# Will this change to a Trainium2 kernel pass its check?

The kernel runs 3 model parts in a row (siglip, confl, internlm) on the 8 cores of one Trainium2 chip. It is written with Tile and Bass and kept as a source tree under src/, which a build step joins into one file. The check builds it, runs it in the instruction-level simulator with the race detector on, and compares the outputs with a reference. The source before the change passes.

## The change

~~~diff
--- a/src/common/plan.py
+++ b/src/common/plan.py
@@ -31,10 +31,12 @@
     yield chain(67776, 86272, ("hI", [128, 8, 128], BF), ("it1", [128, 384], F), ("it2", [128, 384], F), ("rot", [128, 384], F), ("vN", [128, 128], BF),
                 ("snew", [128, 2], F), ("qb", [128, 256], BF), ("qI", [128, 128, 2], BF), ("sT", [128, 256], F), ("im", [128, 4], F), ("isum", [128, 8], F),
                 ("iP", [128, 2, 128], F), ("iPb", [128, 2, 128], BF), ("idiag", [128, 2, 128], BF), ("iPT", [128, 128, 2], BF), ("mixI", [128, 256], BF))
-    yield chain(86272, 119936, ("sw_qkv", [128, 3, 9, 144], BF), ("sw_o", [72, 2, 1152], BF), ("sw_up", [128, 9, 538], BF), ("sw_down", [128, 5, 1152], BF))
-    yield chain(86272, 119936, ("vC", [128, 128, 128], BF))
-    yield chain(119936, 167040, ("cw_f1up", [128, 8, 512], BF), ("cw_f1down", [128, 4, 1024], BF), ("cw_qkv", [128, 3, 8, 128], BF), ("cw_o", [128, 1, 1024], BF),
+    yield chain(94880, 128480, ("sw_qkv", [128, 3, 9, 144], BF), ("sw_o", [72, 2, 1152], BF), ("sw_up", [128, 9, 538], BF), ("sw_down", [128, 5, 1152], BF))
+    yield chain(86272, 102656, ("vC0", [128, 64, 128], BF))
+    yield chain(102656, 110848, ("iw_o", [128, 2, 2048], BF))
+    yield chain(112096, 128480, ("vC1", [128, 64, 128], BF))
+    yield chain(128480, 175584, ("cw_f1up", [128, 8, 512], BF), ("cw_f1down", [128, 4, 1024], BF), ("cw_qkv", [128, 3, 8, 128], BF), ("cw_o", [128, 1, 1024], BF),
                 ("cw_pw1", [128, 2, 8, 128], BF), ("cw_pw2", [128, 1, 1024], BF), ("cw_f2up", [128, 8, 512], BF), ("cw_f2down", [128, 4, 1024], BF))
-    yield chain(119936, 144512, ("iw_qkv", [128, 16, 512], BF), ("iw_o", [128, 2, 2048], BF))
-    yield chain(167040, SLAB, ("kTc", [128, 128, 128], BF), ("kst", [128, 2, 16, 128], BF), ("ics", [128, 2, 64], BF))
+    yield chain(128480, 144864, ("iw_qkv", [128, 16, 512], BF))
+    yield chain(175584, SLAB, ("kTc", [128, 128, 128], BF), ("ics", [128, 2, 64], BF))
 
--- a/src/common/sems.py
+++ b/src/common/sems.py
@@ -1,11 +1,11 @@
 LOCAL = """up_pe up_act dn_pe dn_act dn_dve
 at_s at_m at_e at_p at_t at_c at_v at_x
-con_pool con_dve con_rows fin fin2 res_in vec_in2 n1_dve n1_pe n1_evd n1_act qk_pe qk_dve qk_act v_pe v_act v_dve res_pe res_act
+con_pool con_dve con_rows fin fin1 fin2 res_in vec_in2 n1_dve n1_pe n1_evd n1_act qk_pe qk_dve qk_act v_pe v_act v_dve res_pe res_act
 vec_in cst_dve cst_pool vec_pe vec_dve rot_pe rot_dve rot_act tab_pe tab_dve
 glu_pe glu_act glu_dve cv_pe cv_dve cv_tr cv_act
-sent kt_pe kt_act il_pe il_dve il_act fold_dve il_fold fold_pe fold_pool hand_pe y_dve""".split()
+sent kt_pe kt_act il_pe il_dve il_act fold_dve il_fold fold_pe fold_w hand_pe y_dve""".split()
 HALVES = ["own_pe", "own_dve"]
-REMOTE = ["gat0", "gat1", "sct0", "sct1", "conv", "yout", "last", "free"]
+REMOTE = ["gat0", "gat1", "sct0", "sct1", "conv", "yout0", "yout1", "last", "free"]
 class Sems:
     def __init__(self, tc):
         for n in LOCAL:
--- /dev/null
+++ b/src/common/warm.py
@@ -0,0 +1,4 @@
+def warm(nc, a, n, bank):
+    for _ in range(n):
+        nc.tensor.matmul(a.f32(bank), a["ident"][:, :], a["noise"][:, :], start=True, stop=True, skip_group_check=True)
+
--- a/src/internlm/keys.py
+++ b/src/internlm/keys.py
@@ -1,14 +1,14 @@
 from src.internlm import plan
 GROUP = 8
 def chunk(nc, a, s, stream, c, banks):
-    t, st = nc.tensor, a["kst"][:, c % 2, :, :]
+    t = nc.tensor
     t.wait_ge(*stream.at(plan.KEYS + c))
     for i in range(2):
         ps, n = a.b16(banks[i]), 2 * c + i
         if n > 1:
             t.wait_ge(s.kt_act, n - 1)
         for b in range(GROUP):
-            x = t.transpose(ps[:, b * 128 : b * 128 + 128], st[:, GROUP * i + b, :], a["ident"][:, :])
+            x = t.transpose(ps[:, b * 128 : b * 128 + 128], a["kTc"][:, GROUP * n + b, :], a["ident"][:, :])
         x.then_inc(s.kt_pe, 1)
         nc.scalar.wait_ge(s.kt_pe, n + 1)
         nc.scalar.copy(a["kTc"][:, GROUP * n : GROUP * n + GROUP, :].rearrange("p b s -> p (b s)"), ps).then_inc(s.kt_act, 1)
--- a/src/internlm/mix.py
+++ b/src/internlm/mix.py
@@ -8,9 +8,10 @@
     t.matmul(ps, a["vN"][:, :], a["idiag"][:, :, :].rearrange("p g b -> p (g b)"), start=True, stop=False, skip_group_check=True)
     t.wait_ge(s.il_dve, 7)
     for b in range(B):
-        if b % plan.VB == 0:
-            t.wait_ge(*stream.at(plan.VALS + b // plan.VB))
-        x = t.matmul(out[:, b, :], a["vC"][:, b, :], a["iPT"][:, b, :], start=False, stop=b == B - 1, skip_group_check=True)
+        part, c = b // 64, b % 64
+        if c % plan.VB == 0:
+            t.wait_ge(*stream.at((plan.VALS2 if part else plan.VALS) + c // plan.VB))
+        x = t.matmul(out[:, b, :], a[f"vC{part}"][:, c, :], a["iPT"][:, b, :], start=False, stop=b == B - 1, skip_group_check=True)
     x.then_inc(s.il_pe, 1)
     nc.vector.wait_ge(s.il_pe, 7)
     nc.vector.tensor_copy(a["mixI"][:, :], ps).then_inc(s.il_dve, 1)
--- a/src/internlm/plan.py
+++ b/src/internlm/plan.py
@@ -1,20 +1,21 @@
 KEYS = 32
 VALS = KEYS + 8
-W = VALS + 4
-WO, ICOS, ISIN = range(W + 6, W + 9)
+W = VALS + 2
+VALS2 = W + 6
+WO, ICOS, ISIN = range(VALS2 + 2, VALS2 + 5)
 KB, VB = 16, 32
 def vectors(vec, ins):
     for i in range(2):
         vec.columns(f"ilm_g{i}", ins["internlm_g_a"][1024 * i : 1024 * i + 1024])
-def keys(nc, a, s, stream, ins, c):
-    if c > 1:
-        nc.sync.wait_ge(s.kt_pe, 2 * (c - 1))
+def keys(nc, a, stream, ins):
     src = ins["internlm_k_past"].rearrange("b k s e -> s (b k) e")
-    stream.load(nc.sync, KEYS + c, a["kst"][:, c % 2, :, :], src[:, KB * c : KB * c + KB, :])
-def values(nc, a, stream, ins):
+    for c in range(8):
+        stream.load(nc.sync, KEYS + c, a["kTc"][:, KB * c : KB * c + KB, :], src[:, KB * c : KB * c + KB, :])
+def values(nc, a, stream, ins, part):
     src = ins["internlm_v_past"].rearrange("b k s e -> s (b k) e")
-    for c in range(4):
-        stream.load(nc.sync, VALS + c, a["vC"][:, VB * c : VB * c + VB, :], src[:, VB * c : VB * c + VB, :])
+    for c in range(2):
+        lo = 64 * part + VB * c
+        stream.load(nc.sync, (VALS2 if part else VALS) + c, a[f"vC{part}"][:, VB * c : VB * c + VB, :], src[:, lo : lo + VB, :])
 def weights(nc, a, stream, ins):
     lo, i = 0, W
     for n in ("w_q", "w_k", "w_v"):
--- a/src/internlm/qkv.py
+++ b/src/internlm/qkv.py
@@ -6,12 +6,12 @@
 ALU = mybir.AluOpType
 AX = mybir.AxisListType
 def fold(nc, a, s, stream, gains):
-    p = nc.gpsimd
+    v = nc.vector
     for i in range(6):
-        p.wait_ge(*stream.at(plan.W + i))
+        v.wait_ge(*stream.at(plan.W + i))
     for c in range(K):
         w = a["iw_qkv"][:, c, :]
-        x = p.tensor_scalar(w, w, gains(c // 8)[:, c % 8 : c % 8 + 1], None, ALU.mult)
+        x = v.tensor_scalar(w, w, gains(c // 8)[:, c % 8 : c % 8 + 1], None, ALU.mult)
     x.then_inc(s.il_fold, 1)
 def project(nc, a, s, arrived, hook):
     t, v, hI = nc.tensor, nc.vector, a["hI"]
--- a/src/schedule.py
+++ b/src/schedule.py
@@ -13,8 +13,9 @@
 from src.siglip import layer as siglip
 from src.siglip import plan as splan
 BF = mybir.dt.bfloat16
-LATER = ("y2", "mixI")
-LAST = "vN idiag iPT vC mixI iw_o part0 recv0 perm y1_1 sel y2"
+TAIL = "hI it1 it2 rot vN snew qb qI sT im isum iP iPb idiag iPT hall1 ident ident32 ics iw_qkv kTc xown recv0 sel selg brow st mv tot nw gout gsum eps y1_0 y1_1"
+LAST = "vN idiag iPT vC0 vC1 mixI iw_o part0 recv0 perm y1_1 sel y2"
+LATER = "y2 mixI y1_0 hI it1 it2 rot vN snew qb qI sT im isum iP iPb idiag iPT".split()
 def prologue(nc, a, s, stream, ins, vs, vc):
     splan.vectors(vs, ins)
     splan.load(nc, a, stream, ins)
@@ -28,23 +29,16 @@
     iplan.vectors(vc, ins)
     vc.close()
     cplan.load(nc, a, stream, ins, pid)
-    nc.tensor.wait_ge(s.con_dve, 1)
-    nc.tensor.wait_ge(s.vec_in, 16 * len(vs.loads))
-    g = vs.col["g_m"]
-    vectors.finish(nc, a, vs, a["colS"], a["rowS"], a["vecS"], 7, (s.vec_in, 16 * len(vs.loads)), (s.vec_pe, 0), (s.vec_dve, 0), ((g, g + 9),))
-    nc.scalar.wait_ge(s.vec_dve, 1)
-    nc.vector.wait_ge(s.vec_dve, 1)
-def later_loads(nc, a, s, stream, ins, vc):
     nc.sync.wait_ge(s.con_rows, 2)
     vectors.load(nc.sync, vc, a["colC"], a["rowC"], s.vec_in2)
-    for c in range(8):
-        iplan.keys(nc, a, s, stream, ins, c)
-        if c == 2:
-            nc.sync.wait_ge(s.dn_pe, 24)
-            iplan.values(nc, a, stream, ins)
-            nc.sync.wait_ge(s.dn_pe, 32)
-            iplan.weights(nc, a, stream, ins)
-    nc.sync.wait_ge(s.dn_pe, 40)
+    iplan.keys(nc, a, stream, ins)
+    nc.tensor.wait_ge(s.con_dve, 1)
+def later_loads(nc, a, s, stream, ins):
+    nc.sync.wait_ge(s.v_pe, 4)
+    iplan.values(nc, a, stream, ins, 0)
+    nc.sync.wait_ge(s.gat[1], 48)
+    iplan.weights(nc, a, stream, ins)
+    iplan.values(nc, a, stream, ins, 1)
     iplan.last(nc, a, stream, ins)
 def blocks(nc, a, s, stream, vs, vc, full):
     S, C = (lambda n: a["vecS"][:, vs.col[n] :]), (lambda n: a["vecC"][:, vc.col[n] :])
@@ -54,7 +48,13 @@
     got = lambda h, k, row, factor: chain.collect(nc, a, s, h, k, cplan.ROW[row][1], factor, stream.at(cplan.ROW[row][0]))
     take = lambda h: chain.handover(nc, a, s, h, 1, 288, stream.at(splan.BD))
     go = lambda h, k, n: chain.settle(nc, a, s, h, k, C(f"g_{n}"), C(f"b_{n}"))
-    siglip.start(nc, a, s, stream, raw("b_a"), raw("g_a"), S("b_q"))
+    loaded, g = (s.vec_in, 16 * len(vs.loads)), vs.col["g_m"]
+    def finish():
+        vectors.finish(nc, a, vs, a["colS"], a["rowS"], a["vecS"], 7, loaded, (s.vec_pe, 0), (s.vec_dve, 0), ((g, g + 9),))
+        nc.scalar.wait_ge(s.vec_dve, 1)
+        nc.vector.wait_ge(s.vec_dve, 1)
+        nc.tensor.wait_ge(s.vec_dve, 1)
+    siglip.start(nc, a, s, stream, loaded, raw("b_a"), raw("g_a"), S("b_q"), finish)
     siglip.mixes(nc, a, s, stream)
     gains = [(vc.col[n], vc.col[n] + 8) for n in cplan.GAINS + ("ilm_g0", "ilm_g1")] + [(vc.col["g_dw"], vc.col["g_dw"] + 1)]
     vectors.finish(nc, a, vc, a["colC"], a["rowC"], a["vecC"], 4, (s.vec_in2, 16 * len(vc.loads)), (s.vec_pe, 1), (s.vec_dve, 1), gains)
@@ -64,11 +64,12 @@
         key(h)
         siglip.collect(nc, a, s, stream, h)
         siglip.spread(nc, a, s, h, S("g_m"), S("b_m"))
+    key(2)
     up_bias = a["vecS"][:, vs.col["b_up"] : vs.col["b_up"] + 4], S("b_up_t")
     siglip.up(nc, a, s, stream, 0, up_bias)
     tables.expand(nc, a, s, stream, C("taps"))
     siglip.down(nc, a, s, stream, 0)
-    nc.tensor.wait_ge(s.kt_act, 4)
+    nc.tensor.wait_ge(s.kt_act, 6)
     tables.turn(nc, a, s, stream)
     siglip.up(nc, a, s, stream, 1, up_bias)
     take(0)
@@ -85,22 +86,23 @@
     got(1, 2, "b_f1down", 0.5)
     go(1, 2, "a")
     cqkv.rotate(nc, a, s, 0)
-    for h in range(2):
-        outputs.send(nc, s, full[0], a[f"y0_{h}"][:, :], h, s.yout)
     cqkv.project(nc, a, s, stream, 1, 3, 32, C1)
     cqkv.rotate(nc, a, s, 1)
+    nc.gpsimd.wait_ge(s.gat[1], 48)
+    for h in range(2):
+        outputs.send(nc, s, full[0], a[f"y0_{h}"][:, :], h, s.yout0)
     attn.run(nc, a, s, stream, 8, 4, 32, {})
     for h in range(2):
-        key(2 + h)
+        key(3 + h)
         got(h, 3, "b_o", 1.0)
         go(h, 3, "c")
-    key(4)
     nc.tensor.wait_ge(s.dn_act, 20)
     nc.tensor.wait_ge(s.dn_dve, 20)
     for h in range(2):
         conv.glu(nc, a, s, stream, h, 4, C1)
     nc.tensor.wait_ge(s.kt_act, 10)
     conv.taps(nc, a, s)
+    iqkv.fold(nc, a, s, stream, lambda t: C(f"ilm_g{t}"))
     conv.norm(nc, a, s, C1)
     for h in range(2):
         conv.project(nc, a, s, stream, h, 40 + 4 * h)
@@ -110,25 +112,27 @@
         got(h, 4, "b_pw2", 1.0)
         go(h, 4, "f2")
     key(7)
-    iqkv.fold(nc, a, s, stream, lambda t: C(f"ilm_g{t}"))
     up2 = lambda j, h: ff.up(nc, a, s, stream, h, "f2", 18 + 4 * j, 5, C("b_f2up"), cplan.F2UP)
     down2 = lambda j, h, *hooks: ff.down(nc, a, s, stream, h, "f2", 18 + 4 * j, 48 + 4 * j, cplan.F2DOWN, hooks)
     up2(0, 1)
     down2(0, 1)
     up2(1, 0)
     got(1, 5, "b_f2down", 0.5)
-    def finish():
+    def last_norm():
         chain.mean(nc, a, s, 1, 5)
         chain.final(nc, a, s, 1, 5)
-    down2(1, 0, finish)
+    down2(1, 0, last_norm)
     spread.run(nc, a, s, 3, 11)
-    iqkv.project(nc, a, s, 6, lambda: got(0, 5, "b_f2down", 0.5))
+    nc.gpsimd.wait_ge(s.gat[1], 96)
+def tail(nc, a, s, stream, full):
+    got = lambda: chain.collect(nc, a, s, 0, 5, cplan.ROW["b_f2down"][1], 0.5, stream.at(cplan.B_F2))
+    outputs.send(nc, s, full[1], a["y1_1"][:, :], 1, s.yout1)
+    iqkv.project(nc, a, s, 6, got)
     chain.mean(nc, a, s, 0, 5)
     iqkv.rotate(nc, a, s, stream)
     chain.final(nc, a, s, 0, 5)
-    for j, h in enumerate((1, 0)):
-        nc.gpsimd.wait_ge(s.y_dve, 3 + j)
-        outputs.send(nc, s, full[1], a[f"y1_{h}"][:, :], h, s.yout)
+    nc.gpsimd.wait_ge(s.y_dve, 4)
+    outputs.send(nc, s, full[1], a["y1_0"][:, :], 0, s.yout1)
     scores.cached(nc, a, s)
     scores.softmax(nc, a, s)
 def run(tc, ins, outs):
@@ -140,15 +144,19 @@
     s, stream = Sems(tc), Stream(tc)
     vs, vc = vectors.Vectors(), vectors.Vectors()
     full = [nc.dram_tensor(f"full{i}", list(o.shape), BF) for i, o in enumerate(outs)]
-    with tc.tile_critical(name="layers", done={(s.fin, 1): a.listed(None, range(8), LATER) + [full[0][:, :], full[1][:, :]]}):
+    with tc.tile_critical(name="blocks", done={(s.fin, 1): a.listed(None, range(8), LATER) + [full[0][:, :]]}):
         prologue(nc, a, s, stream, ins, vs, vc)
-        later_loads(nc, a, s, stream, ins, vc)
+        later_loads(nc, a, s, stream, ins)
         blocks(nc, a, s, stream, vs, vc, full)
-        nc.sync.wait_ge(s.il_dve, 7)
-        nc.sync.wait_ge(s.y_dve, 4)
-        nc.sync.wait_ge(s.yout, 16 * 16)
+        for sem, n in ((s.gat[1], 96), (s.y_dve, 3), (s.yout0, 16 * 8), (s.il_dve, 1), (s.dn_act, 28), (s.dn_dve, 28), (s.up_act, 26), stream.at(iplan.ISIN)):
+            nc.sync.wait_ge(sem, n)
         nc.sync.nop().then_inc(s.fin, 1)
     outputs.store(nc.sync, outs[0], full[0])
+    with tc.tile_critical(name="tail", done={(s.fin1, 1): a.listed(TAIL, (0, 1, 2, 3, 4, 5)) + [full[1][:, :]]}):
+        tail(nc, a, s, stream, full)
+        for sem, n in ((s.il_dve, 7), (s.yout1, 16 * 8)):
+            nc.sync.wait_ge(sem, n)
+        nc.sync.nop().then_inc(s.fin1, 1)
     outputs.store(nc.sync, outs[1], full[1])
     with tc.tile_critical(name="last", done={(s.fin2, 1): a.listed(LAST, (0, 1, 2, 3, 5, 6)) + [full[2][:, :]]}):
         mix.values(nc, a, s, stream)
--- a/src/siglip/layer.py
+++ b/src/siglip/layer.py
@@ -4,18 +4,23 @@
 from src.siglip.config import D, DH, FF, K, W
 ACT = mybir.ActivationFunctionType
 O_PIECES = 12
-def start(nc, a, s, stream, bias, gain, rows):
-    qkv.fold(nc, a, s, stream, bias, gain)
+def start(nc, a, s, stream, loaded, bias, gain, rows, finish):
+    nc.tensor.wait_ge(*loaded)
+    qkv.fold(nc, a, s, stream, bias)
     entry.residual(nc, a, s)
     for pair in range(2):
         for j in range(2):
             entry.statistics(nc, a, 2 * pair + j, stream.at(plan.X0 + 2 * pair + j))
         entry.normalize(nc, a, s, pair)
         if pair == 0:
-            qkv.biases(nc, a, s, rows)
+            nc.vector.wait_ge(*loaded)
+            qkv.scale(nc, a, s, gain)
         for j in range(2):
             entry.turn(nc, a, s, 2 * pair + j)
             entry.keep(nc, a, s, 2 * pair + j)
+        if pair == 0:
+            finish()
+            qkv.biases(nc, a, s, rows)
         qkv.keys(nc, a, s, pair)
     qkv.keep(nc, a, s)
     qkv.values(nc, a, s)
--- a/src/siglip/qkv.py
+++ b/src/siglip/qkv.py
@@ -4,7 +4,7 @@
 ALU = mybir.AluOpType
 ACT = mybir.ActivationFunctionType
 BANKS = (4, 7, 5, 6)
-def fold(nc, a, s, stream, bias, gain):
+def fold(nc, a, s, stream, bias):
     t, w, ps = nc.tensor, a["sw_qkv"], a.f32(4, 6)
     for i in range(3):
         t.wait_ge(*stream.at(plan.WQ + i))
@@ -13,9 +13,11 @@
             for c in range(K):
                 x = t.matmul(out, w[:, i, c, hd * DH : hd * DH + DH], bias[:, c : c + 1], start=c == 0, stop=c == K - 1, skip_group_check=True)
         x.then_inc(s.fold_pe, 1)
-        nc.gpsimd.wait_ge(s.fold_pe, i + 1)
-        g = gain.unsqueeze(2).broadcast_to([128, K, QKV])
-        nc.gpsimd.tensor_tensor(w[:, i, :, :], w[:, i, :, :], g, ALU.mult).then_inc(s.fold_pool, 1)
+def scale(nc, a, s, gain):
+    w = a["sw_qkv"]
+    for i in range(3):
+        nc.vector.wait_ge(s.fold_pe, i + 1)
+        nc.vector.tensor_tensor(w[:, i, :, :], w[:, i, :, :], gain.unsqueeze(2).broadcast_to([128, K, QKV]), ALU.mult).then_inc(s.fold_w, 1)
 def biases(nc, a, s, rows):
     nc.vector.wait_ge(s.fold_pe, 3)
     nc.vector.tensor_tensor(a["qkvb"][0:DH, :], a.f32(4, 6)[0:DH, :], rows[0:DH, 0:6], ALU.add).then_inc(s.fold_dve, 1)
@@ -28,7 +30,7 @@
         t.wait_ge(s.res_act, 2)
     for g in range(4):
         i, hd = g // 2, g % 2
-        t.wait_ge(s.fold_pool, i + 1)
+        t.wait_ge(s.fold_w, i + 1)
         ps = a.f32(BANKS[g])[0:DH, h * 256 : h * 256 + 256]
         for c in range(K):
             x = t.matmul(ps, w[:, i, c, hd * DH : hd * DH + DH], h1[:, c, h * 256 : h * 256 + 256], start=c == 0, stop=c == K - 1, skip_group_check=True)
@@ -45,7 +47,7 @@
             nc.vector.tensor_scalar(a["qT"][0:DH, hd, :], ps, b, SCALE, ALU.add, ALU.mult).then_inc(s.qk_dve, 1)
 def values(nc, a, s):
     t, h1, w = nc.tensor, a["h1"], a["sw_qkv"]
-    t.wait_ge(s.fold_pool, 3)
+    t.wait_ge(s.fold_w, 3)
     for u in range(4):
         ps = a.f32(u, QKV)
         for c in range(K):
~~~

## Review

The diff moves slab offsets in src/common/plan.py and splits the layers section of src/schedule.py into blocks and tail. From the first hunk: which tiles share bytes in the slab, and how are chain, listed and the slab size defined?

~~~text
$ cat -n src/common/plan.py | sed -n '1,80p'
1	from concourse import mybir
2	BF, F = mybir.dt.bfloat16, mybir.dt.float32
3	SLAB = 208896
4	def chain(o, end, *items):
5	    out = {}
6	    for name, shape, dtype in items:
7	        n = 4 if dtype == F else 2
8	        for s in shape[1:]:
9	            n *= s
10	        out[name] = (o, shape, dtype)
11	        o += -(-n // 32) * 32
12	    assert o <= end, (items[0][0], o, end)
13	    return out
14	def tables():
15	    yield chain(0, 2176, ("ident", [128, 128], BF), ("sel", [128, 2, 32], BF), ("gsum", [128, 128], F), ("selg", [4, 128], BF), ("perm", [128, 128], BF),
16	                ("fold", [128, 32], F), ("ident32", [128, 128], F), ("eps", [128, 4], F))
17	    yield chain(2176, 11072, ("colS", [128, 48], BF), ("colC", [128, 96], BF), ("rowS", [128, 128], BF), ("rowC", [128, 128], BF), ("vecS", [128, 64], F), ("vecC", [128, 128], F),
18	                ("brow", [4, 8, 288], BF), ("gout", [128, 2, 256], F), ("qkvb", [128, 6], F))
19	    yield chain(11072, 22528, ("xown", [128, 2, 288], F), ("xn0", [128, 288], BF), ("xn1", [128, 288], BF), ("tmp0", [128, 288], F), ("tmp1", [128, 288], F),
20	                ("xt0", [128, 288], BF), ("xt1", [128, 288], BF), ("hsend0", [128, 288], BF), ("hsend1", [128, 288], BF), ("st", [128, 2, 6], F),
21	                ("mv", [128, 2, 2], F), ("tot", [128, 2, 4], F), ("nw", [128, 2, 2, 4], F), ("y0_0", [128, 288], BF), ("y0_1", [128, 288], BF), ("y1_0", [128, 256], BF), ("y1_1", [128, 256], BF), ("y2", [128, 256], BF))
22	    yield chain(22528, 55296, ("hall0", [128, 8, 288], BF), ("hall1", [128, 8, 288], BF), ("part0", [128, 2, 1152], BF), ("part1", [128, 2, 1152], BF),
23	                ("recv0", [128, 2, 1152], BF), ("recv1", [128, 2, 1152], BF), ("hid0", [128, 5, 256], BF), ("hid1", [128, 5, 256], BF))
24	    yield chain(22528, 50176, ("h1", [128, 9, 512], BF), ("xnat", [128, 4, 1152], BF), ("xn1_0", [128, 1152], BF), ("xn1_1", [128, 1152], BF),
25	                ("st1", [128, 4, 3, 6], F), ("mv1", [128, 4, 2], F), ("nx1", [128, 2, 2], F), ("nw1", [128, 2, 2, 2], F), ("x64", [64, 1152], BF))
26	    yield chain(55296, 67776, ("qT", [128, 2, 512], BF), ("kT", [128, 2, 512], BF), ("V", [128, 4, 144], BF), ("P", [128, 3, 512], BF),
27	                ("PT", [128, 2, 512], BF), ("mixT", [128, 2, 512], BF), ("sm", [128, 4, 4], F))
28	    yield chain(67776, 86272, ("cs", [128, 2, 4, 32], BF), ("cexp", [128, 8, 128], BF), ("cosT", [128, 512], BF), ("sinT", [128, 512], BF), ("swap", [128, 128], BF),
29	                ("diag", [128, 15, 128], BF), ("uT", [128, 526], BF), ("qraw", [128, 512], BF), ("kraw", [128, 512], BF), ("vraw", [128, 2, 256], BF), ("rt", [128, 2, 256], F),
30	                ("sig", [128, 2, 256], F), ("cst", [128, 4, 6], F), ("cmv", [128, 4, 2], F), ("csq", [128, 2, 4], F), ("ctot", [128, 2, 4], F), ("cstall", [128, 8, 8], F), ("cn", [128, 4, 128], BF))
31	    yield chain(67776, 86272, ("hI", [128, 8, 128], BF), ("it1", [128, 384], F), ("it2", [128, 384], F), ("rot", [128, 384], F), ("vN", [128, 128], BF),
32	                ("snew", [128, 2], F), ("qb", [128, 256], BF), ("qI", [128, 128, 2], BF), ("sT", [128, 256], F), ("im", [128, 4], F), ("isum", [128, 8], F),
33	                ("iP", [128, 2, 128], F), ("iPb", [128, 2, 128], BF), ("idiag", [128, 2, 128], BF), ("iPT", [128, 128, 2], BF), ("mixI", [128, 256], BF))
34	    yield chain(86272, 119936, ("sw_qkv", [128, 3, 9, 144], BF), ("sw_o", [72, 2, 1152], BF), ("sw_up", [128, 9, 538], BF), ("sw_down", [128, 5, 1152], BF))
35	    yield chain(86272, 119936, ("vC", [128, 128, 128], BF))
36	    yield chain(119936, 167040, ("cw_f1up", [128, 8, 512], BF), ("cw_f1down", [128, 4, 1024], BF), ("cw_qkv", [128, 3, 8, 128], BF), ("cw_o", [128, 1, 1024], BF),
37	                ("cw_pw1", [128, 2, 8, 128], BF), ("cw_pw2", [128, 1, 1024], BF), ("cw_f2up", [128, 8, 512], BF), ("cw_f2down", [128, 4, 1024], BF))
38	    yield chain(119936, 144512, ("iw_qkv", [128, 16, 512], BF), ("iw_o", [128, 2, 2048], BF))
39	    yield chain(167040, SLAB, ("kTc", [128, 128, 128], BF), ("kst", [128, 2, 16, 128], BF), ("ics", [128, 2, 64], BF))
~~~

That table gives the sizes: sw_qkv would take 94880-102656, sw_o to 107264, sw_up to 116960; vC0 then lies over sw_qkv, iw_o over sw_o and sw_up, vC1 over sw_up and sw_down, iw_qkv over cw_f1up and cw_f1down. Lines 4-13 give the tiles of a chain one offset after another, each size rounded up to 32 bytes; listed is not shown there. From the src/schedule.py hunks: which waits and engine order did the old sections have?

~~~text
$ cat -n src/schedule.py | sed -n '14,93p'
14	from src.siglip import plan as splan
15	BF = mybir.dt.bfloat16
16	LATER = ("y2", "mixI")
17	LAST = "vN idiag iPT vC mixI iw_o part0 recv0 perm y1_1 sel y2"
18	def prologue(nc, a, s, stream, ins, vs, vc):
19	    splan.vectors(vs, ins)
20	    splan.load(nc, a, stream, ins)
21	    nc.scalar.wait_ge(s.con_rows, 1)
22	    vectors.load(nc.scalar, vs, a["colS"], a["rowS"], s.vec_in)
23	    consts.make(nc, a, s)
24	    pid = nc.sync.partition_id()
25	    entry.residual_load(nc, a, s, ins, pid)
26	    splan.load_rest(nc, a, stream, ins)
27	    cplan.vectors(vc, ins, pid)
28	    iplan.vectors(vc, ins)
29	    vc.close()
30	    cplan.load(nc, a, stream, ins, pid)
31	    nc.tensor.wait_ge(s.con_dve, 1)
32	    nc.tensor.wait_ge(s.vec_in, 16 * len(vs.loads))
33	    g = vs.col["g_m"]
34	    vectors.finish(nc, a, vs, a["colS"], a["rowS"], a["vecS"], 7, (s.vec_in, 16 * len(vs.loads)), (s.vec_pe, 0), (s.vec_dve, 0), ((g, g + 9),))
35	    nc.scalar.wait_ge(s.vec_dve, 1)
36	    nc.vector.wait_ge(s.vec_dve, 1)
37	def later_loads(nc, a, s, stream, ins, vc):
38	    nc.sync.wait_ge(s.con_rows, 2)
39	    vectors.load(nc.sync, vc, a["colC"], a["rowC"], s.vec_in2)
40	    for c in range(8):
41	        iplan.keys(nc, a, s, stream, ins, c)
42	        if c == 2:
43	            nc.sync.wait_ge(s.dn_pe, 24)
44	            iplan.values(nc, a, stream, ins)
45	            nc.sync.wait_ge(s.dn_pe, 32)
46	            iplan.weights(nc, a, stream, ins)
47	    nc.sync.wait_ge(s.dn_pe, 40)
48	    iplan.last(nc, a, stream, ins)
49	def blocks(nc, a, s, stream, vs, vc, full):
50	    S, C = (lambda n: a["vecS"][:, vs.col[n] :]), (lambda n: a["vecC"][:, vc.col[n] :])
51	    C1 = lambda n: C(n)[:, 0:1]
52	    raw = lambda n: a["colS"][:, vs.col[n] : vs.col[n] + 9]
53	    key = lambda c: keys.chunk(nc, a, s, stream, c, (4, 7))
54	    got = lambda h, k, row, factor: chain.collect(nc, a, s, h, k, cplan.ROW[row][1], factor, stream.at(cplan.ROW[row][0]))
55	    take = lambda h: chain.handover(nc, a, s, h, 1, 288, stream.at(splan.BD))
56	    go = lambda h, k, n: chain.settle(nc, a, s, h, k, C(f"g_{n}"), C(f"b_{n}"))
57	    siglip.start(nc, a, s, stream, raw("b_a"), raw("g_a"), S("b_q"))
58	    siglip.mixes(nc, a, s, stream)
59	    gains = [(vc.col[n], vc.col[n] + 8) for n in cplan.GAINS + ("ilm_g0", "ilm_g1")] + [(vc.col["g_dw"], vc.col["g_dw"] + 1)]
60	    vectors.finish(nc, a, vc, a["colC"], a["rowC"], a["vecC"], 4, (s.vec_in2, 16 * len(vc.loads)), (s.vec_pe, 1), (s.vec_dve, 1), gains)
61	    nc.tensor.wait_ge(s.vec_dve, 2)
62	    nc.vector.wait_ge(s.res_act, 2)
63	    for h in range(2):
64	        key(h)
65	        siglip.collect(nc, a, s, stream, h)
66	        siglip.spread(nc, a, s, h, S("g_m"), S("b_m"))
67	    up_bias = a["vecS"][:, vs.col["b_up"] : vs.col["b_up"] + 4], S("b_up_t")
68	    siglip.up(nc, a, s, stream, 0, up_bias)
69	    tables.expand(nc, a, s, stream, C("taps"))
70	    siglip.down(nc, a, s, stream, 0)
71	    nc.tensor.wait_ge(s.kt_act, 4)
72	    tables.turn(nc, a, s, stream)
73	    siglip.up(nc, a, s, stream, 1, up_bias)
74	    take(0)
75	    siglip.down(nc, a, s, stream, 1, (lambda: go(0, 1, "f1"),))
76	    up1 = lambda h: ff.up(nc, a, s, stream, h, "f1", 10 + 4 * h, 2, C("b_f1up"), cplan.F1UP)
77	    down1 = lambda h, *hooks: ff.down(nc, a, s, stream, h, "f1", 10 + 4 * h, 24 + 4 * h, cplan.F1DOWN, hooks)
78	    up1(0)
79	    take(1)
80	    down1(0, lambda: go(1, 1, "f1"))
81	    up1(1)
82	    got(0, 2, "b_f1down", 0.5)
83	    down1(1, lambda: go(0, 2, "a"))
84	    cqkv.project(nc, a, s, stream, 0, 3, 32, C1)
85	    got(1, 2, "b_f1down", 0.5)
86	    go(1, 2, "a")
87	    cqkv.rotate(nc, a, s, 0)
88	    for h in range(2):
89	        outputs.send(nc, s, full[0], a[f"y0_{h}"][:, :], h, s.yout)
90	    cqkv.project(nc, a, s, stream, 1, 3, 32, C1)
91	    cqkv.rotate(nc, a, s, 1)
92	    attn.run(nc, a, s, stream, 8, 4, 32, {})
93	    for h in range(2):
~~~

Those lines show that the first y0 send ran straight after rotate 0, and that the old sync waits on dn_pe 24, 32 and 40 guarded values, weights and last; whether gat[1] 48 now covers them is open. From the diff names yout0, yout1, gat[1] and y_dve: who increments, who waits, and where are sends and stores written?

~~~text
$ grep -rnE 'yout|y_dve|\.gat\b|\.gat\[|\.free|\.sct|HALVES|REMOTE|def (send|store|listed|at|load|remote|collect|settle|final|mean|handover|run)\b|dma_start|remote_|collective' src
src/schedule.py:89:        outputs.send(nc, s, full[0], a[f"y0_{h}"][:, :], h, s.yout)
src/schedule.py:130:        nc.gpsimd.wait_ge(s.y_dve, 3 + j)
src/schedule.py:131:        outputs.send(nc, s, full[1], a[f"y1_{h}"][:, :], h, s.yout)
src/schedule.py:134:def run(tc, ins, outs):
src/schedule.py:148:        nc.sync.wait_ge(s.y_dve, 4)
src/schedule.py:149:        nc.sync.wait_ge(s.yout, 16 * 16)
src/internlm/mix.py:30:    exchange.scatter(nc, s, flat(a["recv0"]).unsqueeze(1), part.unsqueeze(1), s.sct[0])
src/internlm/mix.py:33:def collect(nc, a, s, round_):
src/internlm/mix.py:36:    t.wait_ge(s.sct[0], ARRIVE * round_)
src/internlm/spread.py:8:def run(nc, a, s, y_done, own_done):
src/internlm/spread.py:10:    nc.scalar.wait_ge(s.y_dve, y_done)
src/internlm/spread.py:24:    exchange.gather(nc, s, a["hall1"][:, :, 0:256], hs, s.gat[1])
src/internlm/qkv.py:18:    v.wait_ge(s.gat[1], ARRIVE * arrived)
src/internlm/qkv.py:19:    nc.scalar.wait_ge(s.gat[1], ARRIVE * arrived)
src/common/outputs.py:1:def send(nc, s, full, src, h, sem):
src/common/outputs.py:6:        nc.gpsimd.remote_dma_broadcast_einops(out, part, remote_sem=sem, local_sem=s.sent, repeat="R u i w -> S R u i w")
src/common/outputs.py:10:    nc.gpsimd.remote_dma_broadcast_einops(out, part, remote_sem=sem, local_sem=s.sent, repeat="R q i w -> S R i q w")
src/common/outputs.py:11:def store(eng, out, full):
src/common/outputs.py:13:    eng.dma_start(out=view(out), in_=view(full))
src/common/arena.py:19:    def listed(self, names, banks, without=()):
src/common/stream.py:5:    def at(self, i):
src/common/stream.py:7:    def load(self, eng, i, out, in_):
src/common/stream.py:10:        eng.dma_start(out=out, in_=in_).then_inc(self.ring[i % RING], 16)
src/common/mlp.py:7:    t.wait_ge(s.gat[h], ARRIVE * arrived)
src/common/vectors.py:19:def load(eng, vec, cols, rows, sem):
src/common/vectors.py:21:        eng.dma_start(out=(rows if turned else cols)[p, f], in_=ap).then_inc(sem, 16)
src/common/own.py:12:    t.wait_ge(s.sct[h], ARRIVE * (k + 1))
src/common/attention.py:52:def run(nc, a, s, n, q, k, v, mix, bias, dh, rows, hooks):
src/common/exchange.py:3:    return nc.gpsimd.remote_dma_broadcast_einops(out, src, remote_sem=sem, local_sem=s.sent, repeat="R p f -> S p R f")
src/common/exchange.py:5:    return nc.gpsimd.remote_dma_broadcast_einops(out, src, remote_sem=sem, local_sem=s.sent, rearrange="R (S i) u f -> S (R i) u f")
src/common/exchange.py:7:    i = nc.gpsimd.remote_sem_update_broadcast(sem, s.sent, release=list(bufs))
src/common/exchange.py:8:    assert i.ins.remote_sem_inc() == ARRIVE, i.ins.remote_sem_inc()
src/common/sems.py:6:sent kt_pe kt_act il_pe il_dve il_act fold_dve il_fold fold_pe fold_pool hand_pe y_dve""".split()
src/common/sems.py:7:HALVES = ["own_pe", "own_dve"]
src/common/sems.py:8:REMOTE = ["gat0", "gat1", "sct0", "sct1", "conv", "yout", "last", "free"]
src/common/sems.py:13:        for n in HALVES:
src/common/sems.py:15:        for n in REMOTE:
src/common/sems.py:17:        self.gat, self.sct = (self.gat0, self.gat1), (self.sct0, self.sct1)
src/confl/ff.py:13:def send(nc, a, s, h):
src/confl/ff.py:14:    exchange.scatter(nc, s, a[f"recv{h}"][:, :, 0:D], a[f"part{h}"][:, :, 0:D], s.sct[h])
(62 lines in all)
~~~

Among its printed lines, the grep showed the waits on gat and yout, y_dve waits in spread.run and at schedule lines 130 and 148, and that src/common/stream.py line 10 increments a ring semaphore at i % RING. The diff issues the eight key loads in one loop and adds the load number VALS2; from that line: what is RING, and does it tell loads in flight apart?

~~~text
$ cat -n src/common/stream.py | sed -n '1,20p'
1	RING = 16
2	class Stream:
3	    def __init__(self, tc):
4	        self.ring = [tc.alloc_semaphore(f"load{i}") for i in range(RING)]
5	    def at(self, i):
6	        return self.ring[i % RING], 16 * (i // RING + 1)
7	    def load(self, eng, i, out, in_):
8	        if i >= RING:
9	            eng.wait_ge(self.ring[i % RING], 16 * (i // RING))
10	        eng.dma_start(out=out, in_=in_).then_inc(self.ring[i % RING], 16)
~~~

The earlier grep placed outputs.send and outputs.store in src/common/outputs.py, where line 6 and line 10 name remote DMA on sem with local semaphore s.sent. The diff splits yout in yout0 and yout1 and moves the sends: does send itself wait for the y tiles, and what count should each receiver reach?

~~~text
$ cat -n src/common/outputs.py | sed -n '1,20p'
1	def send(nc, s, full, src, h, sem):
2	    w = src.shape[1]
3	    for g in range(4):
4	        out = full[256 * h : 256 * h + 256, w * g : w * g + w].rearrange("(u r i) w -> r u i w", u=2, r=8)
5	        part = src[32 * g : 32 * g + 32, :].rearrange_multi_partition("(u i) w -> u i w", u=2)
6	        nc.gpsimd.remote_dma_broadcast_einops(out, part, remote_sem=sem, local_sem=s.sent, repeat="R u i w -> S R u i w")
7	def send_blocks(nc, s, full, src, sem):
8	    out = full.rearrange("(r i) (q w) -> r i q w", r=8, q=8)
9	    part = src.rearrange_multi_partition("(q i) w -> q i w", q=8)
10	    nc.gpsimd.remote_dma_broadcast_einops(out, part, remote_sem=sem, local_sem=s.sent, repeat="R q i w -> S R i q w")
11	def store(eng, out, full):
12	    view = lambda t: t.rearrange("(p r) c -> p (r c)", p=128)
13	    eng.dma_start(out=view(out), in_=view(full))
~~~

stream.py shows 16 ring semaphores, each load from number 16 on waiting for load i-16; outputs.send has no wait of its own, 4 broadcasts a half. Now open: the diff moves qkv.biases after turn and finish, while src/siglip/qkv.py keeps bank 4 for folded biases. What makes keys wait before it overwrites bank 4 or 7?

~~~text
$ cat -n src/siglip/qkv.py | sed -n '1,64p'
1	from concourse import mybir
2	from src.siglip import plan
3	from src.siglip.config import DH, HEADS, K, QKV, SCALE
4	ALU = mybir.AluOpType
5	ACT = mybir.ActivationFunctionType
6	BANKS = (4, 7, 5, 6)
7	def fold(nc, a, s, stream, bias, gain):
8	    t, w, ps = nc.tensor, a["sw_qkv"], a.f32(4, 6)
9	    for i in range(3):
10	        t.wait_ge(*stream.at(plan.WQ + i))
11	        for hd in range(HEADS):
12	            out = ps[0:DH, 2 * i + hd : 2 * i + hd + 1]
13	            for c in range(K):
14	                x = t.matmul(out, w[:, i, c, hd * DH : hd * DH + DH], bias[:, c : c + 1], start=c == 0, stop=c == K - 1, skip_group_check=True)
15	        x.then_inc(s.fold_pe, 1)
16	        nc.gpsimd.wait_ge(s.fold_pe, i + 1)
17	        g = gain.unsqueeze(2).broadcast_to([128, K, QKV])
18	        nc.gpsimd.tensor_tensor(w[:, i, :, :], w[:, i, :, :], g, ALU.mult).then_inc(s.fold_pool, 1)
19	def biases(nc, a, s, rows):
20	    nc.vector.wait_ge(s.fold_pe, 3)
21	    nc.vector.tensor_tensor(a["qkvb"][0:DH, :], a.f32(4, 6)[0:DH, :], rows[0:DH, 0:6], ALU.add).then_inc(s.fold_dve, 1)
22	def keys(nc, a, s, h):
23	    t, h1, w = nc.tensor, a["h1"], a["sw_qkv"]
24	    t.wait_ge(s.n1_act, 2 * h + 2)
25	    t.wait_ge(s.n1_evd, 2 * h + 2)
26	    if not h:
27	        t.wait_ge(s.fold_dve, 1)
28	        t.wait_ge(s.res_act, 2)
29	    for g in range(4):
30	        i, hd = g // 2, g % 2
31	        t.wait_ge(s.fold_pool, i + 1)
32	        ps = a.f32(BANKS[g])[0:DH, h * 256 : h * 256 + 256]
33	        for c in range(K):
34	            x = t.matmul(ps, w[:, i, c, hd * DH : hd * DH + DH], h1[:, c, h * 256 : h * 256 + 256], start=c == 0, stop=c == K - 1, skip_group_check=True)
35	        x.then_inc(s.qk_pe, 1)
36	def keep(nc, a, s):
37	    for g in range(4):
38	        i, hd = g // 2, g % 2
39	        ps, b = a.f32(BANKS[g])[0:DH, :], a["qkvb"][0:DH, g : g + 1]
40	        if i:
41	            nc.scalar.wait_ge(s.qk_pe, 5 + g)
42	            nc.scalar.activation(a["kT"][0:DH, hd, :], ps, ACT.Identity, bias=b).then_inc(s.qk_act, 1)
43	        else:
44	            nc.vector.wait_ge(s.qk_pe, 5 + g)
45	            nc.vector.tensor_scalar(a["qT"][0:DH, hd, :], ps, b, SCALE, ALU.add, ALU.mult).then_inc(s.qk_dve, 1)
46	def values(nc, a, s):
47	    t, h1, w = nc.tensor, a["h1"], a["sw_qkv"]
48	    t.wait_ge(s.fold_pool, 3)
49	    for u in range(4):
50	        ps = a.f32(u, QKV)
51	        for c in range(K):
52	            x = t.matmul(ps, h1[:, c, u * 128 : u * 128 + 128], w[:, 2, c, :], start=c == 0, stop=c == K - 1)
53	        x.then_inc(s.v_pe, 1)
54	        eng, sem = ((nc.scalar, s.v_act), (nc.vector, s.v_dve))[u % 2]
55	        eng.wait_ge(s.v_pe, u + 1)
56	        (eng.tensor_copy if u % 2 else eng.copy)(a["V"][:, u, 0:QKV], ps).then_inc(sem, 1)
~~~

keys waits fold_dve 1 and fold_w, so bank 4 is kept from keys until biases reads it, and scale follows fold_pe for each part. Whether entry.turn, now ahead of biases and finish, writes bank 4 or 7, or needs vecS, those lines did not show. From entry.turn in the start hunk: which banks and engines does it use?

~~~text
$ cat -n src/siglip/entry.py | sed -n '1,70p'
1	from concourse import bass, mybir
2	from src.common.rsqrt import FACTOR, rsqrt
3	from src.siglip import plan
4	from src.siglip.config import EPS, K, W
5	ALU = mybir.AluOpType
6	CUT = 5
7	def statistics(nc, a, t, loaded):
8	    v, x, st = nc.vector, a["xnat"][:, t, :], a["st1"][:, t, :, :]
9	    v.wait_ge(*loaded)
10	    for i in range(3):
11	        v.bn_stats(st[:, i, :], x[:, i * 384 : i * 384 + 384])
12	    v.drain()
13	    v.bn_aggr(a["mv1"][:, t, :], st)
14	def normalize(nc, a, s, pair):
15	    v, mv, nx = nc.vector, a["mv1"], a["nx1"][:, pair, :]
16	    v.drain()
17	    v.tensor_scalar(nx, mv[:, 2 * pair : 2 * pair + 2, 1], -1.0, -EPS, ALU.mult, ALU.add)
18	    r = rsqrt(v, nx, a["nw1"][:, pair, :, :])
19	    v.drain()
20	    v.tensor_scalar(r, r, FACTOR, None, ALU.mult)
21	    v.drain()
22	    for j in range(2):
23	        t = 2 * pair + j
24	        if pair:
25	            v.wait_ge(s.n1_pe, 2 * j + 2)
26	        v.tensor_scalar(a[f"xn1_{j}"][:, :], a["xnat"][:, t, :], mv[:, t, 0:1], r[:, j : j + 1], ALU.subtract, ALU.mult).then_inc(s.n1_dve, 1)
27	def turn(nc, a, s, t):
28	    p, xn = nc.tensor, a[f"xn1_{t % 2}"][:, :].rearrange("r (p c) -> r c p", c=K)
29	    p.wait_ge(s.n1_dve, t + 1)
30	    for first, last, b, sem in ((0, CUT, 0, s.n1_act), (CUT, K, 2, s.n1_evd)):
31	        if t > 1:
32	            p.wait_ge(sem, t - 1)
33	        for c in range(first, last):
34	            o = (c - first) * 128
35	            i = p.transpose(a.b16(b + t % 2)[:, o : o + 128], xn[:, c, :], a["ident"][:, :])
36	        i.then_inc(s.n1_pe, 1)
37	def keep(nc, a, s, t):
38	    out = a["h1"][:, :, t * 128 : t * 128 + 128]
39	    view = lambda b, n: a.b16(b + t % 2)[:, 0 : n * 128].rearrange("p (c t) -> p c t", c=n)
40	    nc.scalar.wait_ge(s.n1_pe, 2 * t + 1)
41	    nc.scalar.copy(out[:, 0:CUT, :], view(0, CUT)).then_inc(s.n1_act, 1)
42	    nc.vector.wait_ge(s.n1_pe, 2 * t + 2)
43	    nc.vector.tensor_copy(out[:, CUT:K, :], view(2, K - CUT)).then_inc(s.n1_evd, 1)
44	def residual_load(nc, a, s, ins, pid):
45	    for t in range(4):
46	        nc.sync.dma_start(out=a["x64"][16 * t : 16 * t + 16, :], in_=ins["siglip_x"][bass.ds(pid * 16 + 128 * t, 16), :]).then_inc(s.res_in, 16)
47	def residual(nc, a, s):
48	    nc.tensor.wait_ge(s.res_in, 64)
49	    for h in range(2):
50	        ps, r = a.f32(5 + h, W), slice(32 * h, 32 * h + 32)
51	        for g in range(4):
52	            i = nc.tensor.matmul(ps[32 * g : 32 * g + 32, :], a["ident"][r, r], a["x64"][r, W * g : W * g + W], start=True, stop=True, skip_group_check=True)
53	        i.then_inc(s.res_pe, 1)
54	        nc.scalar.wait_ge(s.res_pe, h + 1)
55	        nc.scalar.copy(a["xown"][:, h, 0:W], ps).then_inc(s.res_act, 1)
~~~

entry.turn writes banks 0-3 and residual banks 5 and 6, so neither touches bank 4, and keys follows fold_dve: biases stays safe. Next hazard, from the diff: sync in blocks waits il_dve 1, while iqkv.project now lies in tail. Who increments il_dve first, and which tiles do fold, project and rotate touch?

~~~text
$ cat -n src/internlm/qkv.py | sed -n '1,72p'
1	from concourse import mybir
2	from src.common import tokens
3	from src.common.exchange import ARRIVE
4	from src.internlm import plan
5	from src.internlm.config import K
6	ALU = mybir.AluOpType
7	AX = mybir.AxisListType
8	def fold(nc, a, s, stream, gains):
9	    p = nc.gpsimd
10	    for i in range(6):
11	        p.wait_ge(*stream.at(plan.W + i))
12	    for c in range(K):
13	        w = a["iw_qkv"][:, c, :]
14	        x = p.tensor_scalar(w, w, gains(c // 8)[:, c % 8 : c % 8 + 1], None, ALU.mult)
15	    x.then_inc(s.il_fold, 1)
16	def project(nc, a, s, arrived, hook):
17	    t, v, hI = nc.tensor, nc.vector, a["hI"]
18	    v.wait_ge(s.gat[1], ARRIVE * arrived)
19	    nc.scalar.wait_ge(s.gat[1], ARRIVE * arrived)
20	    for half, eng, sem in ((0, v, s.il_dve), (1, nc.scalar, s.il_act)):
21	        for c in range(4 * half, 4 * half + 4):
22	            out, src = hI[:, c, :].rearrange("p (r i) -> p r i", r=8), tokens.tile(a["hall1"], c, 1)
23	            x = eng.copy(out, src) if half else eng.tensor_copy(out, src)
24	        x.then_inc(sem, 1)
25	    t.wait_ge(s.il_dve, 2)
26	    t.wait_ge(s.il_act, 2)
27	    t.wait_ge(s.il_fold, 1)
28	    for c in range(K):
29	        x = t.matmul(a.f32(0), hI[:, c % 8, :], a["iw_qkv"][:, c, :], start=c == 0, stop=c == K - 1)
30	        c == 11 and hook()
31	    x.then_inc(s.il_pe, 1)
32	def rotate(nc, a, s, stream):
33	    t, v, ps = nc.tensor, nc.vector, a.f32(0)
34	    v.wait_ge(*stream.at(plan.ICOS))
35	    v.wait_ge(*stream.at(plan.ISIN))
36	    v.wait_ge(s.il_pe, 2)
37	    qk = ps[:, 0:384].rearrange("p (n z e) -> p n z e", n=3, z=2)
38	    cos, sin = (a["ics"][:, i, :].unsqueeze(1).broadcast_to([128, 3, 64]) for i in range(2))
39	    t1, t2, rot = (a[n][:, :].rearrange("p (n z e) -> p n z e", n=3, z=2) for n in ("it1", "it2", "rot"))
40	    for z in range(2):
41	        v.tensor_tensor(t1[:, :, z, :], qk[:, :, z, :], cos, ALU.mult)
42	        v.tensor_tensor(t2[:, :, z, :], qk[:, :, 1 - z, :], sin, ALU.mult)
43	    v.tensor_copy(a["vN"][:, :], ps[:, 384:512])
44	    v.drain()
45	    for z in range(2):
46	        v.tensor_tensor(rot[:, :, z, :], t1[:, :, z, :], t2[:, :, z, :], ALU.add if z else ALU.subtract)
47	    v.drain()
48	    v.tensor_copy(a["qb"][:, :], a["rot"][:, 0:256]).then_inc(s.il_dve, 1)
49	    t.wait_ge(s.il_dve, 3)
50	    pt = a.b16(1, 256)
51	    for g in range(2):
52	        x = t.transpose(pt[:, g * 128 : g * 128 + 128], a["qb"][:, g * 128 : g * 128 + 128], a["ident"][:, :])
53	    x.then_inc(s.il_pe, 1)
54	    k = a["rot"][:, 256:384].unsqueeze(1).broadcast_to([128, 2, 128])
55	    prod = a["it1"][:, 0:256].rearrange("p (g e) -> p g e", g=2)
56	    v.tensor_tensor(prod, a["rot"][:, 0:256].rearrange("p (g e) -> p g e", g=2), k, ALU.mult)
57	    v.wait_ge(s.il_pe, 3)
58	    v.drain()
59	    v.tensor_copy(a["qI"][:, :, :], pt.rearrange("p (g b) -> p b g", g=2)).then_inc(s.il_dve, 1)
60	    v.tensor_reduce(a["snew"][:, :], prod, AX.X, ALU.add)
~~~

Those lines use bank 0 and bank 1, and project waits il_dve 2 after its one increment; the first increment was not shown there, so that question stays open. From key(2), which the diff puts ahead of siglip.up: which code uses banks 4 and 7, the keys banks, and who waits kt_act?

~~~text
$ grep -rnE 'a\.(f32|b16)\(|kt_act|il_dve, 1\)|B_F2\b' src
src/schedule.py:71:    nc.tensor.wait_ge(s.kt_act, 4)
src/schedule.py:102:    nc.tensor.wait_ge(s.kt_act, 10)
src/internlm/mix.py:6:    t, ps = nc.tensor, a.f32(5, 256)
src/internlm/mix.py:16:    nc.vector.tensor_copy(a["mixI"][:, :], ps).then_inc(s.il_dve, 1)
src/internlm/mix.py:23:            x = t.matmul(a.f32(bank), a["mixI"][:, g * 128 : g * 128 + 128], a["iw_o"][:, g, n * 512 : n * 512 + 512], start=g == 0, stop=g == 1)
src/internlm/mix.py:27:        (eng.tensor_copy if n % 2 else eng.copy)(part[:, n * 512 : n * 512 + 512], a.f32(bank)).then_inc(sem, 1)
src/internlm/mix.py:34:    t, ps, recv = nc.tensor, a.f32(6, 256), flat(a["recv0"])
src/internlm/mix.py:42:    nc.vector.tensor_copy(a["y2"][:, :], ps).then_inc(s.il_dve, 1)
src/internlm/spread.py:14:    t.matmul(a.f32(BANK, 1), a["gsum"][:, :], st[:, 0:1], start=True, stop=True).then_inc(s.il_pe, 1)
src/internlm/spread.py:16:    v.tensor_scalar(tot[:, 1:2], a.f32(BANK, 1), -1.0 / 256, -EPS, ALU.mult, ALU.add)
src/internlm/spread.py:22:    v.transpose(hs.rearrange("p (c t) -> p c t", c=8), a["xn1"][:, 0:256].rearrange("p (q c) -> p c q", c=8)).then_inc(s.il_dve, 1)
src/internlm/spread.py:23:    nc.gpsimd.wait_ge(s.il_dve, 1)
src/internlm/scores.py:7:    t, ps = nc.tensor, a.f32(2, 256)
src/internlm/scores.py:10:    t.wait_ge(s.kt_act, 16)
src/internlm/scores.py:18:        x = t.transpose(a.f32(3, 256)[:, g * 128 : g * 128 + 128], a["sT"][:, g * 128 : g * 128 + 128], a["ident32"][:, :])
src/internlm/scores.py:21:    v, sc = a.f32(3, 256).rearrange("p (g s) -> p g s", g=2), nc.scalar
src/internlm/scores.py:28:    d.tensor_scalar(m[:, 2:4], m[:, 0:2], -SCALE, None, ALU.mult).then_inc(s.il_dve, 1)
src/internlm/scores.py:42:    x.then_inc(s.il_dve, 1)
src/internlm/scores.py:44:    pt = a.b16(4, 256)
src/internlm/scores.py:49:    d.tensor_copy(a["iPT"][:, :, :], pt.rearrange("p (g b) -> p b g", g=2)).then_inc(s.il_dve, 1)
src/internlm/qkv.py:29:        x = t.matmul(a.f32(0), hI[:, c % 8, :], a["iw_qkv"][:, c, :], start=c == 0, stop=c == K - 1)
src/internlm/qkv.py:33:    t, v, ps = nc.tensor, nc.vector, a.f32(0)
src/internlm/qkv.py:48:    v.tensor_copy(a["qb"][:, :], a["rot"][:, 0:256]).then_inc(s.il_dve, 1)
src/internlm/qkv.py:50:    pt = a.b16(1, 256)
src/internlm/qkv.py:59:    v.tensor_copy(a["qI"][:, :, :], pt.rearrange("p (g b) -> p b g", g=2)).then_inc(s.il_dve, 1)
src/internlm/keys.py:7:        ps, n = a.b16(banks[i]), 2 * c + i
src/internlm/keys.py:9:            t.wait_ge(s.kt_act, n - 1)
src/internlm/keys.py:14:        nc.scalar.copy(a["kTc"][:, GROUP * n : GROUP * n + GROUP, :].rearrange("p b s -> p (b s)"), ps).then_inc(s.kt_act, 1)
src/common/mlp.py:10:        ps = a.f32((n + m) % 2, 256)
src/common/mlp.py:24:        ps, (sem, eng) = a.f32(2 + q % 2, cols), ((s.dn_act, nc.scalar), (s.dn_dve, nc.vector))[q % 2]
src/common/vectors.py:23:    v, ps, n, w = nc.vector, a.b16(bank, 128), vec.nrows, vec.width
src/common/own.py:7:    t, ps, recv, sel = nc.tensor, a.f32(BANK + h, W), a[f"recv{h}"], a["sel"]
src/common/own.py:20:    v.scalar_tensor_tensor(x, a.f32(BANK + h, W), factor, x, ALU.mult, ALU.add)
src/common/own.py:31:    t, ps = nc.tensor, a.f32(BANK + h, 2)
src/common/own.py:36:    v, ps, tot = nc.vector, a.f32(BANK + h, 2), a["tot"][:, h, :]
src/common/attention.py:10:    nc.tensor.matmul(a.f32(i % 2), q(i % 2, i // 2), k(i % 2), start=True, stop=True).then_inc(s.at_s, 1)
src/common/attention.py:13:    nc.vector.tensor_reduce(a["sm"][:, i % 4, 0:1], a.f32(i % 2), AX.X, ALU.max, negate=True).then_inc(s.at_m, 1)
src/common/attention.py:19:    nc.scalar.activation(a["P"][:, i % 3, :], a.f32(i % 2), ACT.Exp, bias=sm[:, 0:1], accum_out=sm[:, 1:2]).then_inc(s.at_e, 1)
src/common/attention.py:27:    t, P, ps = nc.tensor, a["P"][:, i % 3, :], a.b16(5 + i % 2, 512)
src/common/attention.py:38:    nc.scalar.copy(a["PT"][:, i % 2, :], a.b16(5 + i % 2, 512)).then_inc(s.at_c, 1)
(73 lines in all)
~~~

src/internlm/spread.py line 22 raises il_dve by 1 and line 23 makes gpsimd wait for it, inside blocks, so the il_dve 1 wait has its increment there; schedule line 71 holds tables.turn for the keys copies, and the mlp uses banks 0-3. From src/common/own.py in that list, behind collect, mean and final now in tail: which banks, tiles and waits are used, and are they in TAIL with banks 0-5?

~~~text
$ cat -n src/common/own.py | sed -n '1,60p'
1	from concourse import mybir
2	from src.common.exchange import ARRIVE
3	from src.common.rsqrt import rsqrt
4	ALU = mybir.AluOpType
5	BANK = 5
6	def total(nc, a, s, h, k, W, bias, *loaded):
7	    t, ps, recv, sel = nc.tensor, a.f32(BANK + h, W), a[f"recv{h}"], a["sel"]
8	    t.wait_ge(s.own_dve[h], 2 * k)
9	    for load in loaded:
10	        t.wait_ge(*load)
11	    t.matmul(ps[:, :], a["selg"][:, :], bias, start=True, stop=False, skip_group_check=True)
12	    t.wait_ge(s.sct[h], ARRIVE * (k + 1))
13	    for u in range(2):
14	        for g in range(4):
15	            i = t.matmul(ps[32 * g : 32 * g + 32, :], sel[:, u, :], recv[:, u, g * W : g * W + W], start=False, stop=u == 1, skip_group_check=True)
16	    i.then_inc(s.own_pe[h], 1)
17	def update(nc, a, s, h, k, W, factor=1.0):
18	    v, x = nc.vector, a["xown"][:, h, 0:W]
19	    v.wait_ge(s.own_pe[h], 2 * k + 1)
20	    v.scalar_tensor_tensor(x, a.f32(BANK + h, W), factor, x, ALU.mult, ALU.add)
21	    v.drain()
22	    rows(nc, a, s, h, W)
23	def rows(nc, a, s, h, W):
24	    v, st, mv = nc.vector, a["st"][:, h, :], a["mv"][:, h, :]
25	    v.bn_stats(st, a["xown"][:, h, 0:W])
26	    v.drain()
27	    v.bn_aggr(mv, st)
28	    v.drain()
29	    v.scalar_tensor_tensor(mv[:, 1:2], mv[:, 0:1], mv[:, 0:1], mv[:, 1:2], ALU.mult, ALU.add).then_inc(s.own_dve[h], 1)
30	def average(nc, a, s, h, k, eps):
31	    t, ps = nc.tensor, a.f32(BANK + h, 2)
32	    t.wait_ge(s.own_dve[h], 2 * k + 1)
33	    t.matmul(ps, a["ident32"][:, :], eps, start=True, stop=False)
34	    t.matmul(ps, a["gsum"][:, :], a["mv"][:, h, :], start=False, stop=True).then_inc(s.own_pe[h], 1)
35	def moments(nc, a, s, h, k):
36	    v, ps, tot = nc.vector, a.f32(BANK + h, 2), a["tot"][:, h, :]
37	    v.wait_ge(s.own_pe[h], 2 * k + 2)
38	    v.tensor_copy(tot[:, 0:2], ps)
39	    v.drain()
40	    v.scalar_tensor_tensor(tot[:, 2:3], tot[:, 0:1], tot[:, 0:1], tot[:, 1:2], ALU.mult, ALU.subtract)
41	    rsqrt(v, tot[:, 2:3], a["nw"][:, h, :, 0:1])
42	    v.drain()
43	def normalize(nc, a, s, h, k, W, gain, bias):
44	    v, xn, tmp, hs, K = nc.vector, a[f"xn{h}"], a[f"tmp{h}"], a[f"hsend{h}"], W // 32
45	    moments(nc, a, s, h, k)
46	    v.tensor_scalar(xn[:, 0:W], a["xown"][:, h, 0:W], a["tot"][:, h, 0:1], a["nw"][:, h, 0, 0:1], ALU.subtract, ALU.mult)
47	    v.drain()
48	    turned = a[f"xt{h}"][:, 0:W]
49	    v.transpose(turned.rearrange("p (c t) -> p c t", c=K), xn[:, 0:W].rearrange("p (q c) -> p c q", c=K))
50	    v.drain()
51	    view = lambda t: t[:, 0:W].rearrange("p (c t) -> p c t", c=K)
52	    col = lambda c: c[:, 0:K].unsqueeze(2).broadcast_to([128, K, 32])
53	    v.tensor_tensor(view(tmp), view(turned), col(gain), ALU.mult)
54	    v.drain()
55	    v.tensor_tensor(view(hs), view(tmp), col(bias), ALU.add).then_inc(s.own_dve[h], 1)
~~~

In own.py total, update, rows, average and moments with h 0 use bank 5, recv0, sel, selg, xown, st, mv, gsum, ident32, tot and nw; these tiles are in TAIL and bank 5 is among the banks 0-5 beside it, and update waits on own_pe for total. From the diff names B_F2, fold_pool, vC, kst, listed and free: do stale uses remain, what does listed return, where does a release stand, and who else uses sync?

~~~text
$ grep -rnE 'B_F2\b|fold_pool|"vC"|"kst"|release|listed|s\.free|exchange\.[a-z]+\(nc, s, \[|nc\.sync\.|y_dve|y0_|y1_|tc\.|self\.live|names|def b16|def f32|without|tile_pool|LAST\b' src
src/schedule.py:17:LAST = "vN idiag iPT vC mixI iw_o part0 recv0 perm y1_1 sel y2"
src/schedule.py:24:    pid = nc.sync.partition_id()
src/schedule.py:38:    nc.sync.wait_ge(s.con_rows, 2)
src/schedule.py:43:            nc.sync.wait_ge(s.dn_pe, 24)
src/schedule.py:45:            nc.sync.wait_ge(s.dn_pe, 32)
src/schedule.py:47:    nc.sync.wait_ge(s.dn_pe, 40)
src/schedule.py:89:        outputs.send(nc, s, full[0], a[f"y0_{h}"][:, :], h, s.yout)
src/schedule.py:130:        nc.gpsimd.wait_ge(s.y_dve, 3 + j)
src/schedule.py:131:        outputs.send(nc, s, full[1], a[f"y1_{h}"][:, :], h, s.yout)
src/schedule.py:135:    nc = tc.nc
src/schedule.py:143:    with tc.tile_critical(name="layers", done={(s.fin, 1): a.listed(None, range(8), LATER) + [full[0][:, :], full[1][:, :]]}):
src/schedule.py:147:        nc.sync.wait_ge(s.il_dve, 7)
src/schedule.py:148:        nc.sync.wait_ge(s.y_dve, 4)
src/schedule.py:149:        nc.sync.wait_ge(s.yout, 16 * 16)
src/schedule.py:150:        nc.sync.nop().then_inc(s.fin, 1)
src/schedule.py:153:    with tc.tile_critical(name="last", done={(s.fin2, 1): a.listed(LAST, (0, 1, 2, 3, 5, 6)) + [full[2][:, :]]}):
src/internlm/mix.py:13:        x = t.matmul(out[:, b, :], a["vC"][:, b, :], a["iPT"][:, b, :], start=False, stop=b == B - 1, skip_group_check=True)
src/internlm/mix.py:35:    t.matmul(ps, a["perm"][:, :], a["y1_1"][:, :], start=True, stop=False, skip_group_check=True)
src/internlm/spread.py:9:    t, v, y, st, tot = nc.tensor, nc.vector, a["y1_1"][:, :], a["mv"][:, 1, :], a["tot"][:, 1, :]
src/internlm/spread.py:10:    nc.scalar.wait_ge(s.y_dve, y_done)
src/internlm/plan.py:11:        nc.sync.wait_ge(s.kt_pe, 2 * (c - 1))
src/internlm/plan.py:13:    stream.load(nc.sync, KEYS + c, a["kst"][:, c % 2, :, :], src[:, KB * c : KB * c + KB, :])
src/internlm/plan.py:17:        stream.load(nc.sync, VALS + c, a["vC"][:, VB * c : VB * c + VB, :], src[:, VB * c : VB * c + VB, :])
src/internlm/keys.py:4:    t, st = nc.tensor, a["kst"][:, c % 2, :, :]
src/common/arena.py:19:    def listed(self, names, banks, without=()):
src/common/arena.py:20:        names = [n for n in self.t if n not in without] if names is None else names.split()
src/common/arena.py:21:        return [self.t[n][(slice(None),) * len(self.t[n].shape)] for n in names] + [self.bank[b][:, :] for b in banks]
src/common/arena.py:24:    def f32(self, i, n=512):
src/common/arena.py:26:    def b16(self, i, n=1024):
src/common/stream.py:4:        self.ring = [tc.alloc_semaphore(f"load{i}") for i in range(RING)]
src/common/plan.py:21:                ("mv", [128, 2, 2], F), ("tot", [128, 2, 4], F), ("nw", [128, 2, 2, 4], F), ("y0_0", [128, 288], BF), ("y0_1", [128, 288], BF), ("y1_0", [128, 256], BF), ("y1_1", [128, 256], BF), ("y2", [128, 256], BF))
src/common/plan.py:35:    yield chain(86272, 119936, ("vC", [128, 128, 128], BF))
src/common/plan.py:39:    yield chain(167040, SLAB, ("kTc", [128, 128, 128], BF), ("kst", [128, 2, 16, 128], BF), ("ics", [128, 2, 64], BF))
src/common/exchange.py:7:    i = nc.gpsimd.remote_sem_update_broadcast(sem, s.sent, release=list(bufs))
src/common/sems.py:6:sent kt_pe kt_act il_pe il_dve il_act fold_dve il_fold fold_pe fold_pool hand_pe y_dve""".split()
src/common/sems.py:12:            setattr(self, n, tc.alloc_semaphore(n))
src/common/sems.py:14:            setattr(self, n, [tc.alloc_semaphore(f"{n}{h}") for h in range(2)])
src/common/sems.py:16:            setattr(self, n, tc.alloc_semaphore(n, fresh=True))
src/confl/chain.py:8:    v, t, x, y, ps = nc.vector, nc.tensor, a["xown"][:, h, :], a[f"y0_{h}"], a.f32(own.BANK + h, Ws)
src/confl/chain.py:11:    v.tensor_tensor(y[:, :], ps, x[:, 0:Ws], own.ALU.add).then_inc(s.y_dve, 1)
(65 lines in all)
~~~

The pattern matched vC and kst only in files the diff edits, and listed returns whole tiles and banks; B_F2 and a release caller did not show in the printed part, where nc.sync stands in src/schedule.py and src/internlm/plan.py. From src/common/mlp.py, behind up_act and dn: do its increments let up_act 26, dn_act 28 and dn_dve 28 be reached, and does siglip.up wait for ACT after key(2)?

~~~text
$ cat -n src/common/mlp.py | sed -n '1,40p'
1	from concourse import mybir
2	from src.common import tokens
3	from src.common.exchange import ARRIVE
4	ACT = mybir.ActivationFunctionType
5	def up(nc, a, s, h, n, K, w, sizes, func, bias, arrived, loaded):
6	    t, hall, hid = nc.tensor, a[f"hall{h}"], a[f"hid{h}"]
7	    t.wait_ge(s.gat[h], ARRIVE * arrived)
8	    t.wait_ge(*loaded)
9	    for m, rows in enumerate(sizes):
10	        ps = a.f32((n + m) % 2, 256)
11	        if n + m > 1:
12	            t.wait_ge(s.up_act, n + m - 1)
13	        for c in range(K):
14	            i = t.matmul(ps[0:rows, :], w(c, m), tokens.half(hall, c), start=c == 0, stop=c == K - 1)
15	        i.then_inc(s.up_pe, 1)
16	        nc.scalar.wait_ge(s.up_pe, n + m + 1)
17	        nc.scalar.activation(hid[0:rows, m, :], ps[0:rows, :], func, bias=bias(m)[0:rows, 0:1]).then_inc(s.up_act, 1)
18	def pieces(D):
19	    return [(u, lo, min(512, D - lo)) for u in range(2) for lo in range(0, D, 512)]
20	def down(nc, a, s, h, n, D, lhs, sizes, w, ready, loaded, hooks=()):
21	    t, part, hooks = nc.tensor, a[f"part{h}"], dict(enumerate(hooks))
22	    t.wait_ge(*loaded)
23	    for q, (u, lo, cols) in enumerate(pieces(D)):
24	        ps, (sem, eng) = a.f32(2 + q % 2, cols), ((s.dn_act, nc.scalar), (s.dn_dve, nc.vector))[q % 2]
25	        t.wait_ge(sem, (n + q) // 2)
26	        for m, rows in enumerate(sizes):
27	            if q == 0 or (u == 1 and lo == 0):
28	                t.wait_ge(*ready[m] if q == 0 else ready[-1])
29	            i = t.matmul(ps, lhs(m, u), w[0:rows, m, lo : lo + cols], start=m == 0, stop=m == len(sizes) - 1)
30	        i.then_inc(s.dn_pe, 1)
31	        eng.wait_ge(s.dn_pe, n + q + 1)
32	        (eng.copy if eng is nc.scalar else eng.tensor_copy)(part[:, u, lo : lo + cols], ps).then_inc(sem, 1)
33	        hooks.get(q, lambda: None)()
34	    done = (n + len(pieces(D))) // 2
35	    nc.gpsimd.wait_ge(s.dn_act, done)
36	    nc.gpsimd.wait_ge(s.dn_dve, done)
~~~

mlp.py shows up_act rising once per block, dn split between ACT and DVE, and line 12 making the third siglip.up block wait for ACT, which runs after its key(2) copies, so these orders hold. B_F2, tables banks, the section internals of Tile and other sync users stayed unread.

## Verdict

1. The change moves slab offsets, loads keys in place into kTc, issues later loads after v_pe 4 and gat[1] 48, folds on DVE, and splits layers into blocks and tail. 2. Bytes: vC0 lies over sw_qkv only and follows v_pe 4, after the fourth values block. iw_o, vC1 and iw_qkv lie over sw_o, sw_up, sw_down, cw_f1up and cw_f1down; dn_pe guarded them before, and the third h=1 gather follows their PE reads through own.total and normalize. 3. Ring: stream.load waits for load i-16, so numbers 32-52 stay ordered. 4. Biases: entry.turn uses banks 0-3, residual 5-6; keys waits fold_dve and fold_w. 5. Keys: PE reads precede the ACT overwrite through kt_pe; siglip.up waits on ACT, and turn waits kt_act 6. 6. Sends: outputs.send does not wait for its tile. The y0 sends run later on the same gpsimd queue; y1_1 precedes il_dve 1, on which gpsimd waits in spread.run; y1_0 waits y_dve 4. Each output has 8 of the old 16 broadcasts, so 128 replaces 256. 7. Heaviest risk: the fin and fin1 waits. il_dve 1 comes from spread.run inside blocks; dn_act, dn_dve and up_act counts are likely reached; collect's tiles are in TAIL and bank 5 is among the banks listed beside it. Peers' last scatter likely follows this core's y1_0 send, so recv0 is free. 8. Open: B_F2, tables banks, Tile's section handling; weighed as likely sound.

Forecast: passes.

## The check

~~~text
tile_stack_siglip_confl_internlm.py: 36 modules, 1283 lines
Relative error of output 0 in the simulator: 3.739e-03
Relative error of output 1 in the simulator: 5.089e-03
Relative error of output 2 in the simulator: 6.544e-03
1 passed
~~~

## What the pass rests on

The check printed 1 passed, with relative errors of 3.739e-03, 5.089e-03 and 6.544e-03 for the three outputs. The diff made one sync wait on gat[1] 48 replace the old dn_pe waits for weights, the second values part and iw_o. In the changed src/schedule.py: which lines wait on gat[1], and which lines stand around that one?

~~~text
$ grep -rnE 'gat\[1\]|v_pe, 4|iplan\.(keys|values|weights|last)' src/schedule.py
34:    iplan.keys(nc, a, stream, ins)
37:    nc.sync.wait_ge(s.v_pe, 4)
38:    iplan.values(nc, a, stream, ins, 0)
39:    nc.sync.wait_ge(s.gat[1], 48)
40:    iplan.weights(nc, a, stream, ins)
41:    iplan.values(nc, a, stream, ins, 1)
42:    iplan.last(nc, a, stream, ins)
91:    nc.gpsimd.wait_ge(s.gat[1], 48)
126:    nc.gpsimd.wait_ge(s.gat[1], 96)
151:        for sem, n in ((s.gat[1], 96), (s.y_dve, 3), (s.yout0, 16 * 8), (s.il_dve, 1), (s.dn_act, 28), (s.dn_dve, 28), (s.up_act, 26), stream.at(iplan.ISIN)):
~~~

The wait on gat[1] 48 in later_loads is the candidate. Its loss would let DMA writes to iw_qkv, iw_o and vC1 meet PE reads of sw_o, sw_up, sw_down and the cw weights. Where do the libraries raise RaceCondition and the conflicting read?

~~~text
$ grep -rnE 'potentially conflicting|RaceCondition|uninitialized' lib/concourse
(library or docs, not printed)
~~~

The grep shows line 39 as the wait on gat[1] 48 on sync between values part 0 and the loads of weights, values part 1 and last. What does the check print with line 39 taken away?

Line 39 of src/schedule.py holds back the loads of iw_qkv, vC1 and iw_o until the third h=1 gather has arrived, which follows the PE reads of sw_o, sw_up, sw_down, cw_f1up and cw_f1down. It replaces the old dn_pe waits for weights, the second values part and iw_o. Without it sync goes on after v_pe 4 and the ring waits, which say nothing of those reads. The DMA then likely fills the shared bytes while siglip still needs its weights, so PE reads bytes that belong to another tensor, with nothing to order the two.

~~~diff
--- a/src/schedule.py
+++ b/src/schedule.py
@@ -36,7 +36,6 @@
 def later_loads(nc, a, s, stream, ins):
     nc.sync.wait_ge(s.v_pe, 4)
     iplan.values(nc, a, stream, ins, 0)
-    nc.sync.wait_ge(s.gat[1], 48)
     iplan.weights(nc, a, stream, ins)
     iplan.values(nc, a, stream, ins, 1)
     iplan.last(nc, a, stream, ins)
~~~

The build should pass and the run should fail: a PE read of siglip weights, likely sw_up, sw_o or sw_down, should be reported as potentially conflicting with vC1 or iw_o; a RaceCondition is the less likely report.

~~~text
tile_stack_siglip_confl_internlm.py: 36 modules, 1282 lines
E   concourse.bass_interp.WorkerRaceCondition: Worker process crashed during simulation: 1 (exit code 1), 2 (exit code 1), 3 (exit code 1), 4 (exit code 1), 5 (exit code 1), 6 (exit code 1), 7 (exit code 1), 8 (exit code 1)
E   Worker 1 raised bass_rust.RaceCondition: Single-core race (core 0)
E   WRITE(timed_kernel/iw_o_192) without proper synchronization with prior op READ(timed_kernel/sw_o_188) which is PE instruction #298, but this WRITE is only synchronized with PE instructions through #207. The current op is SDMA packets on HWDGE queue of SP (qSPDynamicHW) engines 0,1,2,3,4,5,6,7,8,9,10,11,12,13,14,15 (#70 on engine 0).
E   Prior Instruction I-985 :  PE Matmult wait:S[at_x]>=4 out=[dt.float32@bank3_set:[[512, 128], [1, 512]]] in=[dt.bfloat16@timed_kernel/sw_o_188_set:[[2304, 72], [1, 512]], dt.bfloat16@timed_kernel/mixT_151_set+384:[[1024, 72], [1, 128]]] start_tensor_calc=True stop_tensor_calc=False tile_size=(128, 128) tile_position=(0, 0)  layer=timed_kernel
E   Current Instruction I-354 :  SP DMACopy wait:S[load2]>=48 out=[dt.bfloat16@timed_kernel/iw_o_192_set:[[4096, 128], [2048, 2], [1, 2048]]] in=[dt.bfloat16@internlm_w_o_set:[[2048, 128], [262144, 2], [1, 2048]]] queue=qSPDynamicHW mode=Copy oob_is_err=True cce_op=AluOpType.bypass single_packet=False ant_dge_precooked=True  update:S[load2]+=16 layer=timed_kernel
E   Prior READ AP: PhysicalAccessPattern(ap=[[2304, 72], [1, 512]], offset=0, dtype=dt.bfloat16, dynamic_ap_info=None, memref='timed_kernel/sw_o_188', memsetref='timed_kernel/sw_o_188_set', shape_register=None, bass_ap=None)
E   Current WRITE AP: PhysicalAccessPattern(ap=[[4096, 128], [2048, 2], [1, 2048]], offset=0, dtype=dt.bfloat16, dynamic_ap_info=None, memref='timed_kernel/iw_o_192', memsetref='timed_kernel/iw_o_192_set', shape_register=None, bass_ap=None)
E   Shadow view of prior READ:440
E   Shadow view of current WRITE:561
E   Prior Instruction Traceback:
E     File "test_sim_stack_siglip_confl_internlm.py", line 1161, in test_tile_stack_siglip_confl_internlm
E       _rtest()
E     File "test_sim_stack_siglip_confl_internlm.py", line 867, in test_tile_stack_siglip_confl_internlm
E       _ret = tile_stack_siglip_confl_internlm_kernel(tc, ins, outs)
E     File "src/main.py:6, in tile_stack_siglip_confl_internlm_kernel
E       schedule__run(tc, ins, outs)
E     File "src/schedule.py:149, in schedule__run
E       schedule__blocks(nc, a, s, stream, vs, vc, full)
E     File "src/schedule.py:57, in schedule__blocks
E       siglip_layer__mixes(nc, a, s, stream)
E     File "src/siglip/layer.py:41, in siglip_layer__mixes
E       siglip_layer__project(nc, a, s, stream, 1)
E     File "src/siglip/layer.py:45, in siglip_layer__project
E       common_mlp__down(nc, a, s, h, 6 * h, siglip_config__D, lhs, [siglip_config__DH, siglip_config__DH], a["sw_o"], ready, stream.at(siglip_plan__WO))
E     File "src/common/mlp.py:29, in common_mlp__down
E       i = t.matmul(ps, lhs(m, u), w[0:rows, m, lo : lo + cols], start=m == 0, stop=m == len(sizes) - 1)
E   Current Instruction Traceback:
E     File "test_sim_stack_siglip_confl_internlm.py", line 1161, in test_tile_stack_siglip_confl_internlm
E       _rtest()
E     File "test_sim_stack_siglip_confl_internlm.py", line 867, in test_tile_stack_siglip_confl_internlm
E       _ret = tile_stack_siglip_confl_internlm_kernel(tc, ins, outs)
E     File "src/main.py:6, in tile_stack_siglip_confl_internlm_kernel
E       schedule__run(tc, ins, outs)
E     File "src/schedule.py:148, in schedule__run
E       schedule__later_loads(nc, a, s, stream, ins)
E     File "src/schedule.py:41, in schedule__later_loads
E       internlm_plan__last(nc, a, stream, ins)
E     File "src/internlm/plan.py:29, in internlm_plan__last
E       stream.load(nc.sync, internlm_plan__WO, a["iw_o"][:, :, :], ins["internlm_w_o"].rearrange("(g p) n -> p g n", p=128))
E     File "src/common/stream.py:10, in load
E       eng.dma_start(out=out, in_=in_).then_inc(self.ring[i % common_stream__RING], 16)
E   caused by RuntimeError: in instruction I-354: OpDebugInfo(OpDebugInfoData { op_name: None, tensorizer_id: None, filename: Some("tile_stack_siglip_confl_internlm.py"), lineno: Some(59), bass_funcname: Some("common_stream__Stream.load"), kernel_name: Some("test_tile_stack_siglip_confl_internlm:timed_kernel"), 
E   (The other workers' errors are in this exception's `raised`, and on stderr.)
1 failed
~~~

## Why

In src/schedule.py, later_loads makes sync wait for gat[1] 48 before it loads iw_qkv, vC1 and iw_o, whose new offsets overlap earlier weights. Without that wait, worker 1 raised a RaceCondition: the iw_o DMA write on the SP queue was synchronized with PE only through #207, while the sw_o read was PE #298. That isolates the wait for iw_o over sw_o; the runs do not isolate it for iw_qkv or vC1, nor do they isolate the split sends, in-place keys or section counts.

The verdict held, but the forecast of the report slipped: it expected a PE read of overwritten bytes, whereas the report has the sw_o read as prior and the iw_o write as current.

In both passing versions sync loaded iw_o, over bytes of earlier weights, behind dn_pe 40 or gat[1] 48; the run without gat[1] 48 there failed.

Read before the verdict: src/common/plan.py:1-80, src/schedule.py:14-93, src/common/stream.py:1-20, src/common/outputs.py:1-20, src/siglip/qkv.py:1-64, src/siglip/entry.py:1-70, src/internlm/qkv.py:1-72, src/common/own.py:1-60, src/common/mlp.py:1-40.
